# Will this change to a Trainium2 kernel pass its check?

The kernel runs 3 model parts in a row (gemma, jetmoe, whisper) on the 8 cores of one Trainium2 chip. It is written with Tile and Bass and kept as a source tree under src/, which a build step joins into one file. The check builds it, runs it in the instruction-level simulator with the race detector on, and compares the outputs with a reference. The source before the change passes.

## The change

~~~diff
--- a/src/common/arena.py
+++ b/src/common/arena.py
@@ -36,12 +36,12 @@
     def _tag(self, name):
         self.made += 1
         return f"{name}_{self.made}"
-    def tile(self, name, shape, dtype, part=0, parts=1):
+    def tile(self, name, shape, dtype, part=0, parts=1, at=0):
         offset, size = self.at[name]
         step = size // parts // 32 * 32
-        assert size_of(shape, dtype) <= step, (name, shape, step)
+        assert at % 32 == 0 and at + size_of(shape, dtype) <= step, (name, shape, step)
         tag = self._tag(name)
-        return self.pool.tile(list(shape), dtype, name=tag, tag=tag, offset=offset + part * step)
+        return self.pool.tile(list(shape), dtype, name=tag, tag=tag, offset=offset + part * step + at)
     def raw(self, name, offset, shape, dtype):
         tag = self._tag(name)
         return self.pool.tile(list(shape), dtype, name=tag, tag=tag, offset=offset)
--- a/src/common/norms.py
+++ b/src/common/norms.py
@@ -14,12 +14,13 @@
 def layer_norm(nc, consts, stats, x, pieces, out, eps):
     rows = x.shape[0]
     for i, (lo, hi) in enumerate(pieces):
-        nc.vector.bn_stats(out=stats[:, 6 * i : 6 * i + 6], in_=x[:, lo:hi])
+        read = nc.vector.bn_stats(out=stats[:, 6 * i : 6 * i + 6], in_=x[:, lo:hi])
     mean, var, scale = (stats[:, k : k + 1] for k in (18, 19, 20))
     nc.vector.bn_aggr(out=stats[:, 18:20], in_=stats[:, : 6 * len(pieces)])
     nc.vector.tensor_scalar(scale, var, eps, None, op0=ALU.add)
     nc.gpsimd.tensor_tensor(out=scale, in0=scale, in1=consts.neghalf[:rows, :], op=ALU.pow)
     nc.vector.tensor_scalar(out, x, mean, scale, op0=ALU.subtract, op1=ALU.mult)
+    return read
 def pair_sum(nc, arena, consts, bank, part):
     total = arena.bank(bank, [128, 1], F32)
     nc.tensor.matmul(total[:], consts.pair[:], part, start=True, stop=True)
--- a/src/common/reduce.py
+++ b/src/common/reduce.py
@@ -5,11 +5,11 @@
     return min(SPLIT, width - h * SPLIT)
 def parts_of(width, h):
     return [(i, i * STEP, min(STEP, half_width(width, h) - i * STEP)) for i in range(3)]
-def buffers(layer, first, last):
-    return [(f"{layer}_send", 3 * SPLIT * 2, first, last), (f"{layer}_recv", 2 * BLOCKS * SPLIT * 2, first, last)]
+def buffers(layer, first, last, sends=3):
+    return [(f"{layer}_send", sends * SPLIT * 2, first, last), (f"{layer}_recv", 2 * BLOCKS * SPLIT * 2, first, last)]
 class RowSums:
-    def __init__(self, kit, layer, width):
-        self.kit, self.layer, self.width = kit, layer, width
+    def __init__(self, kit, layer, width, sends=3):
+        self.kit, self.layer, self.width, self.sends = kit, layer, width, sends
         self.recv = {}
         for j in range(BLOCKS):
             for h in range(2):
@@ -19,7 +19,7 @@
     def open(self, *others):
         self.kit.exchange.open([*self.recv.values(), *others], len(self.recv) + 2 * len(others))
     def send_tile(self, j, h):
-        return self.kit.arena.tile(f"{self.layer}_send", [P, half_width(self.width, h)], BF16, part=(2 * j + h) % 3, parts=3)
+        return self.kit.arena.tile(f"{self.layer}_send", [P, half_width(self.width, h)], BF16, part=(2 * j + h) % self.sends, parts=self.sends)
     def send(self, j, h, rows):
         self.kit.exchange.scatter(self.recv[j, h][:], rows[:], "R (S p) f -> S (R p) f")
     def fold(self, steps, banks, first=True, last=True):
--- a/src/common/stream.py
+++ b/src/common/stream.py
@@ -1,15 +1,15 @@
 from src.common.order import behind
 from src.common.types import BF16, P
-RING_BYTES = 104 * 1024
+RING_BYTES = 100 * 1024
 class Load:
-    def __init__(self, name, source, chunks, cols, rows=P, parts=None, home=None):
-        self.name, self.chunks, self.cols, self.home = name, chunks, cols, home
+    def __init__(self, name, source, chunks, cols, rows=P, parts=None, home=None, after=None):
+        self.name, self.chunks, self.cols, self.home, self.after = name, chunks, cols, home, after if home else None
         self.parts = parts or [(lambda t: t[:rows], source)]
         self.bytes = chunks * cols * 2
-def blocked(name, w, first, chunks, cols=None, rows=P):
+def blocked(name, w, first, chunks, cols=None, rows=P, **more):
     lo, hi = cols or (0, w.shape[-1])
     source = w[first * rows : (first + chunks) * rows, lo:hi].rearrange("(c p) n -> p c n", p=rows)
-    return Load(name, source, chunks, hi - lo, rows)
+    return Load(name, source, chunks, hi - lo, rows, **more)
 def striped(name, w, first, chunks, cols=None, base=0, count=None, home=None):
     lo, hi = cols or (0, w.shape[-1])
     count = count or w.shape[0] // P
@@ -29,13 +29,15 @@
             self.needs.append(self._before(i))
         assert len({w.name for w in loads}) == len(loads)
         self.done, self.tiles, self.next = set(), {}, 0
-        self.held, self.gate = False, None
+        self.held, self.gate, self.over = False, None, {None}
     def _before(self, i):
         lo, hi = self.place[i]
         return [j for j in range(i) if max(lo, self.place[j][0]) < min(hi, self.place[j][1])]
     def fill(self):
         while not self.held and self.next < len(self.loads) and all(self.loads[j].name in self.done for j in self.needs[self.next]):
             w = self.loads[self.next]
+            if w.after not in self.over:
+                return
             shape, at = [P, w.chunks, w.cols], self.arena.ring_at + self.place[self.next][0]
             t = self.arena.tile(w.home, shape, BF16) if w.home else self.arena.raw(w.name, at, shape, BF16)
             for where, source in w.parts:
@@ -49,6 +51,8 @@
     def resume(self, gate):
         self.held, self.gate = False, gate
         self.fill()
+    def finished(self, layer):
+        self.over.add(layer)
     def take(self, name):
         assert name in self.tiles, f"stream: {name} is not loaded yet"
         return self.tiles[name]
--- a/src/gemma/attention.py
+++ b/src/gemma/attention.py
@@ -6,7 +6,7 @@
 class Attention:
     def __init__(self, kit):
         self.kit = kit
-        self.sums = RowSums(kit, "g_o", D)
+        self.sums = RowSums(kit, "g_o", D, 4)
         self.evac = Evacuate(kit.nc, "av")
         self.s, self.p = {}, {}
     def run(self):
--- a/src/gemma/finish.py
+++ b/src/gemma/finish.py
@@ -5,13 +5,14 @@
 from src.gemma.config import D
 NEXT_D, NEXT_EPS = 2048, 1e-5
 LEAD = 2
-PIECES = [(i, h) for i in range(3) for h in range(2)]
+PIECES = [(0, 0, 640), (1, 0, 512), (0, 640, 1152), (1, 512, 1152)]
 def open_gather(kit):
-    every = {}
-    for k, (i, h) in enumerate(PIECES):
-        lead = LEAD if k == 0 else 0
-        every[i, h] = kit.arena.tile("x3_all", [P, 4, lead + STEP], BF16, part=k, parts=6)
-    kit.exchange.open(list(every.values()))
+    every, at = [], 0
+    for k, (_, lo, hi) in enumerate(PIECES):
+        n = hi - lo + (LEAD if k == 0 else 0)
+        every.append(kit.arena.tile("x3_all", [P, 4, n], BF16, at=at))
+        at += -(-n * 8 // 32) * 32
+    kit.exchange.open(every)
     kit.keep(x3_all=every)
 def finish(kit):
     nc, arena = kit.nc, kit.arena
@@ -30,14 +31,14 @@
     total = norms.pair_sum(nc, arena, kit.consts, 4, small[:, 5:6])
     norms.rstd(nc, kit.consts, small[:, 6:7], total[:], NEXT_D, NEXT_EPS)
     norms.split_float(nc, x3[:, 0:1], x3[:, 1:2], small[:, 6:7])
-    for k, (i, h) in enumerate(PIECES):
+    for k, (h, lo, hi) in enumerate(PIECES):
         lead = LEAD if k == 0 else 0
-        send = x3[64 * h : 64 * h + 64, LEAD + i * STEP - lead : LEAD + (i + 1) * STEP]
-        kit.exchange.gather(kit["x3_all"][i, h][:], send, "R (j p) f -> S (R p) j f", {"j": 4})
+        send = x3[64 * h : 64 * h + 64, LEAD + lo - lead : LEAD + hi]
+        kit.exchange.gather(kit["x3_all"][k][:], send, "R (j p) f -> S (R p) j f", {"j": 4})
     kit.keep(x3=rows)
 def store(kit):
     out = kit.outs[0].rearrange("(j p) d -> p j d", p=P)
-    for (i, h), piece in kit["x3_all"].items():
-        lo = h * SPLIT + i * STEP
-        kit.nc.sync.dma_start(out=out[:, :, lo : lo + STEP], in_=piece[:, :, -STEP:])
+    for (h, lo, hi), piece in zip(PIECES, kit["x3_all"]):
+        first = h * SPLIT + lo
+        kit.nc.sync.dma_start(out=out[:, :, first : first + hi - lo], in_=piece[:, :, lo - hi :])
 
--- a/src/gemma/front.py
+++ b/src/gemma/front.py
@@ -14,15 +14,20 @@
         for t, x in enumerate(kit["g_x"]):
             nc.tensor.transpose(flipped[:, t * P : (t + 1) * P], x[:].rearrange("t (p c) -> t c p", c=DC)[:, c, :], kit.consts.ident[:])
         self.evac.scaled(self.hT[:, c, :], flipped[:], kit["g_ga"][:, c : c + 1])
-    def stats(self, t):
+    def stats(self, step):
         kit, nc = self.kit, self.kit.nc
-        if t == 0:
+        if step == 0:
             kit.keep(g_stats=kit.arena.tile("g_stats", [P, 8], F32), g_diag=kit.arena.tile("g_diag", [P, 4, P], F32))
-        stats, junk = kit["g_stats"], kit.arena.tile("g_junk", [P, D], BF16)
-        total, scale = stats[:, t : t + 1], stats[:, 4 + t : 5 + t]
-        norms.sum_squares(nc, (nc.scalar, nc.vector)[t % 2], junk[:], kit["g_x"][t][:], total)
-        norms.rstd(nc, kit.consts, scale, total, D, EPS)
-        nc.vector.tensor_scalar(kit["g_diag"][:, t, :], kit.consts.ident[:], scale, None, op0=ALU.mult)
+        stats = kit["g_stats"]
+        for t in (2 * (step // 3), 2 * (step // 3) + 1):
+            total, scale = stats[:, t : t + 1], stats[:, 4 + t : 5 + t]
+            if step % 3 == 0:
+                junk = kit.arena.tile("g_junk", [P, D], BF16)
+                norms.sum_squares(nc, (nc.scalar, nc.vector)[t % 2], junk[:], kit["g_x"][t][:], total)
+            elif step % 3 == 1:
+                norms.rstd(nc, kit.consts, scale, total, D, EPS)
+            else:
+                nc.vector.tensor_scalar(kit["g_diag"][:, t, :], kit.consts.ident[:], scale, None, op0=ALU.mult)
     def tables(self):
         kit, nc, arena = self.kit, self.kit.nc, self.kit.arena
         scales = arena.bank(7, [P, 4, P])
--- a/src/gemma/mlp.py
+++ b/src/gemma/mlp.py
@@ -9,12 +9,15 @@
     hidT = arena.tile("g_hidT", [P, FC, 4, CORES, 16], BF16)
     for m0 in range(0, FC, 3):
         banks = [arena.bank(i, [P, CORES, 4, 16]) for i in (0, 1, 2, 3, 5, 6)]
-        order = [(g, i) for g in range(3) for i in range(6)] if m0 == 0 else [(g, i) for i in (0, 3, 1, 4, 2, 5) for g in range(3)]
+        by_piece = [(g, i) for g in range(3) for i in range(6)]
+        order = [(g, i) for i in (0, 3, 1, 4, 2, 5) for g in range(3)] if m0 == 3 else by_piece
         for g, i in order:
             name, m = ("gate", "up")[i // 3], m0 + i % 3
             w = [stream.take(f"g_{name}{g}{half}") for half in range(2)]
             pairs = [(w[k // 3][:, k % 3, m * P : (m + 1) * P], h[g][:, :, k, :]) for k in range(6)]
             last = group(nc, banks[i][:].rearrange("p r j x -> p r (j x)"), pairs, start=g == 0, stop=g == 2)
+            if m0 == 6 and i == 5:
+                stream.free(*[f"g_{n}{g}{half}" for n in ("gate", "up") for half in range(2)])
         if m0 == 0:
             stream.resume(last)
         for i in range(3):
@@ -22,7 +25,6 @@
             nc.scalar.activation(out=act[:], in_=banks[i][:], func=AF.Gelu_apprx_tanh)
             out = hidT[:, m0 + i].rearrange("p j r x -> p r j x")
             nc.vector.tensor_tensor(out, act[:], banks[3 + i][:], op=ALU.mult)
-    stream.free(*[f"g_{n}{g}{half}" for n in ("gate", "up") for g in range(3) for half in range(2)])
     kit.keep(g_hidT=hidT)
 def down(kit):
     nc, arena, stream, hidT = kit.nc, kit.arena, kit.stream, kit["g_hidT"]
@@ -46,5 +48,4 @@
     finish.open_gather(kit)
     kit.fill()
     kit.keep(g_d=sums.fold([(k // 2, k % 2) for k in range(4, 8)], (5, 6, 7), first=False))
-    stream.resume(sums.last)
 
--- a/src/gemma/plan.py
+++ b/src/gemma/plan.py
@@ -33,7 +33,7 @@
     ("g_ga2_bf", SPLIT * 2, "g_qkv", "g_fold"),
     ("g_gm2", SPLIT * 4, "g_up", "g_out"),
     ("g_gm2_bf", SPLIT * 2, "g_qkv", "g_up"),
-    *buffers("g_o", "g_attn", "g_fold"),
+    *buffers("g_o", "g_attn", "g_fold", 4),
     ("g_x2", SPLIT * 4, "g_post", "g_out"),
     ("g_y", SPLIT * 4, "g_post", "g_post"),
     ("g_h2", SPLIT * 2, "g_post", "g_post"),
--- a/src/gemma/qkv.py
+++ b/src/gemma/qkv.py
@@ -3,6 +3,7 @@
 from src.gemma.config import DC, E, T
 from src.gemma.front import Front
 AHEAD = 2
+STATS = (4, 6, 8, 10, 12, 14)
 def project(kit):
     nc, arena, stream = kit.nc, kit.arena, kit.stream
     kit.keep(g_ga=kit.vectors.ready("g_ga", 1.0))
@@ -18,9 +19,9 @@
             front.flip(c)
         if c >= AHEAD:
             products(c - AHEAD)
-        if 4 <= c < 8:
-            front.stats(c - 4)
-        if c == 14:
+        if c in STATS:
+            front.stats(STATS.index(c))
+        if c == 16:
             front.tables()
     stream.free("g_k0", "g_q0", "g_k1", "g_q1")
     kT, qT = (arena.tile(n, [P, 2, T], BF16) for n in ("g_kT", "g_qT"))
--- a/src/gemma/setup.py
+++ b/src/gemma/setup.py
@@ -6,7 +6,7 @@
     nc, x = kit.nc, kit.ins["gemma_x"]
     tiles = [kit.arena.tile(f"g_in{t}", [P, D], BF16) for t in range(4)]
     for t in range(4):
-        nc.sync.dma_start(out=tiles[t][:], in_=x[t * P : (t + 1) * P, :])
+        (nc.sync, nc.scalar)[t % 2].dma_start(out=tiles[t][:], in_=x[t * P : (t + 1) * P, :])
     kit.keep(g_x=tiles)
 def first_loads(kit):
     nc = kit.nc
--- a/src/jetmoe/combine.py
+++ b/src/jetmoe/combine.py
@@ -8,7 +8,7 @@
         self.sums = RowSums(kit, "j", D)
     def piece(self, j, h, banks):
         kit, nc = self.kit, self.kit.nc
-        back, y, extra = kit["j_back"], kit["j_y"], kit.stream.take("j_extra")
+        back, y, extra = kit["j_back"], kit["j_y"], kit.stream.take("j_extra0" if j == 0 else "j_extra1")
         hid, t = kit["j_hid_head" if j == 0 else "j_hid_tail"], slice(j * P, (j + 1) * P)
         own = t if j == 0 else slice((j - 1) * P, j * P)
         pairs = ((back[:, 0, t], y[:, 0]), (hid[:, 1, own], y[:, 1]), (hid[:SB, 0, own], kit.stream.take("j_sd")[:SB, 0]))
@@ -17,7 +17,7 @@
             cols = slice(h * SPLIT + lo, h * SPLIT + lo + width)
             ps = kit.arena.bank(banks[(3 * h + i) % len(banks)], [P, width])
             group(nc, ps[:], [(lhsT, rhs[:, cols]) for lhsT, rhs in pairs])
-            nc.vector.tensor_tensor(send[:, lo : lo + width], ps[:], extra[:, j, cols], op=ALU.add)
+            nc.vector.tensor_tensor(send[:, lo : lo + width], ps[:], extra[:, max(0, j - 1), cols], op=ALU.add)
             if i == 2:
                 self.sums.send(j, h, send)
             yield
@@ -25,11 +25,12 @@
         for h in range(2):
             for _ in self.piece(0, h, (0, 1, 2, 3)):
                 pass
+        self.kit.stream.free("j_extra0")
     def tail(self):
         for j in range(1, BLOCKS):
             for h in range(2):
                 yield from self.piece(j, h, (4, 5))
-        self.kit.stream.free("j_sd", "j_extra")
+        self.kit.stream.free("j_sd", "j_extra1")
     def fold(self, blocks, banks):
         return self.sums.fold([(j, h) for j in blocks for h in range(2)], banks)
 
--- a/src/jetmoe/experts.py
+++ b/src/jetmoe/experts.py
@@ -56,6 +56,8 @@
                 if pending:
                     turn(kit, *pending, evac)
                 pending = (yT, ds)
+        if half == 1:
+            stream.hold()
         stream.free(*[f"j_down{k}" for k in range(first // 2, last // 2)])
     turn(kit, *pending, evac)
 def turn(kit, yT, ds, evac):
--- a/src/jetmoe/gather.py
+++ b/src/jetmoe/gather.py
@@ -1,5 +1,5 @@
 from src.common.matmul import Evacuate, group
-from src.common.reduce import SPLIT, STEP
+from src.common.reduce import SPLIT
 from src.common.types import ALU, BF16, F32, P
 from src.jetmoe.config import D, DC, SLOTS
 class Rows:
@@ -13,16 +13,16 @@
         self.hTe = self.kit.arena.tile("j_hTe", [P, DC, SLOTS], BF16)
         self.evac = Evacuate(self.kit.nc, "va")
         self.kit.keep(j_hTe=self.hTe)
-    def normalize(self, i, half):
-        nc, piece = self.kit.nc, self.kit["x3_all"][i, half]
-        if (i, half) == (0, 0):
+    def normalize(self, k, half, lo, hi):
+        nc, piece = self.kit.nc, self.kit["x3_all"][k]
+        if k == 0:
             nc.vector.tensor_tensor(self.scale[:], piece[:, :, 0], piece[:, :, 1], op=ALU.add)
-        lo = half * SPLIT + i * STEP
-        n = min(STEP, D - lo)
-        first = piece.shape[2] - STEP
+        first, lead = half * SPLIT + lo, piece.shape[2] - (hi - lo)
+        n = min(hi - lo, D - first)
         for j in range(4):
-            nc.vector.tensor_scalar(self.h[:, j, lo : lo + n], piece[:, j, first : first + n], self.scale[:, j : j + 1], None, op0=ALU.mult)
-        return range(lo // P, (lo + n) // P)
+            out, rows = self.h[:, j, first : first + n], piece[:, j, lead : lead + n]
+            nc.vector.tensor_scalar(out, rows, self.scale[:, j : j + 1], None, op0=ALU.mult)
+        return range(first // P, (first + n) // P)
     def gather(self, c):
         kit, nc = self.kit, self.kit.nc
         ps = kit.arena.bank(c % 4, [P, SLOTS])
--- a/src/jetmoe/overflow.py
+++ b/src/jetmoe/overflow.py
@@ -27,8 +27,8 @@
     nc = kit.nc
     count = nc.values_load(kit["j_total"][0:1, 0:1], min_val=0, max_val=T)
     with kit.tc.If(count > SLOTS, preferred_fallthrough_block=False):
-        for piece in pieces:
-            rows.normalize(*piece)
+        for k, piece in enumerate(pieces):
+            rows.normalize(k, *piece)
         for i in range(PASSES):
             one_pass(kit, SLOTS + i * MORE)
 def one_pass(kit, first):
--- a/src/jetmoe/plan.py
+++ b/src/jetmoe/plan.py
@@ -27,22 +27,28 @@
     ("j_hid", FC * SLOTS * 2, "j_up", "j_down"),
     ("j_yT", 2 * 3 * SLOTS * 2, "j_down", "j_down"),
     ("j_y", 2 * D * 2, "j_up", "w_self"),
-    *buffers("j", "j_sum", "w_self"),
+    *buffers("j", "j_down", "w_self"),
     *OVERFLOW,
+    *[(f"j_{n}2{i}", 4 * 512 * 2, "g_out", "j_up") for n in ("gate", "up") for i in range(2)],
     ("x4", SPLIT * 2, "j_out", "w_cross"),
 ]
 COLUMN_GROUPS = ((0, 9), (9, 18), (18, 22))
+HOME = ((2, 0), (2, 1))
 DOWN = ((0, 12), (12, 22))
 def loads(ins, extra):
     gate, up, down, sd = (ins[f"jetmoe_w_{n}"] for n in ("gate", "up", "down", "sd"))
     shared = lambda part: [blocked(f"j_{w}{i}{part}", ins[f"jetmoe_w_{w}"], 8 * i, 8) for i in range(2) for w in ("sg", "su")]
-    out = shared("head")
+    out, ahead = shared("head"), []
     for g, (lo, hi) in enumerate(COLUMN_GROUPS):
         for i in range(4):
-            out += [blocked(f"j_{n}{g}{i}", w[0], 4 * i, 4, (lo * 128, hi * 128)) for n, w in (("gate", gate), ("up", up))]
+            for n, w in (("gate", gate), ("up", up)):
+                at_home = (g, i) in HOME
+                load = blocked(f"j_{n}{g}{i}", w[0], 4 * i, 4, (lo * 128, hi * 128), home=f"j_{n}{g}{i}" if at_home else None, after="gemma")
+                (ahead if at_home else out).append(load)
+    behind = [w.name for w in out].index("j_gate10")
+    out[behind:behind] = ahead
     out += [blocked(f"j_down{i}", down[0], 2 * i, 2) for i in range(FC // 2)]
     out.append(Load("j_sd", sd[:SB, :].rearrange("(c p) n -> p c n", c=1), 1, D, rows=SB))
-    out.append(Load("j_extra", extra[:, :, :], 4, D))
-    out += shared("tail")
-    return out
+    out.append(Load("j_extra0", extra[:, :1, :], 1, D))
+    return out + shared("tail"), Load("j_extra1", extra[:, 1:, :], 3, D)
 
--- a/src/jetmoe/shared.py
+++ b/src/jetmoe/shared.py
@@ -10,8 +10,9 @@
         kit, nc = self.kit, self.kit.nc
         flipped = kit.arena.bank(4 + c % 2, [P, T], BF16)
         for j in range(4):
-            nc.tensor.transpose(flipped[:, j * P : (j + 1) * P], self.h[:, j, c * P : (c + 1) * P], kit.consts.ident[:])
+            last = nc.tensor.transpose(flipped[:, j * P : (j + 1) * P], self.h[:, j, c * P : (c + 1) * P], kit.consts.ident[:])
         self.evac.scaled(self.hT[:, c, :], flipped[:], kit["j_gm"][:, c : c + 1])
+        return last
     def hidden(self, part, lo, hi, banks):
         kit, nc, arena, stream = self.kit, self.kit.nc, self.kit.arena, self.kit.stream
         n = hi - lo
--- a/src/schedule.py
+++ b/src/schedule.py
@@ -21,14 +21,15 @@
 STAGES = ["setup", *plan.STAGES, *moe_plan.STAGES, *whisper_plan.STAGES, "end"]
 HANDOVER = [
     ("x3", (2 + 1152) * 2, "g_out", "j_out"),
-    ("x3_all", 6 * 3104, "g_down", "j_shared"),
+    ("x3_all", 18464, "g_down", "j_shared"),
     ("x4_all", 4 * 2048 * 2, "w_cross", "w_cross"),
 ]
 def all_buffers():
     return consts.BUFFERS + plan.BUFFERS + moe_plan.BUFFERS + whisper_plan.BUFFERS + HANDOVER
 def all_loads(ins, extra):
     whisper = whisper_plan.loads(ins)
-    return plan.loads(ins, whisper[:2]) + moe_plan.loads(ins, extra) + whisper[2:]
+    moe, late = moe_plan.loads(ins, extra)
+    return plan.loads(ins, whisper[:2]) + moe + whisper[2:5] + [late] + whisper[5:]
 def run(tc, ctx, ins, outs):
     nc = tc.nc
     arena = Arena(tc, ctx, STAGES, all_buffers(), RING_BYTES)
@@ -73,17 +74,20 @@
     overflow.overflow(kit, rows, finish.PIECES)
     rows.start()
     side = Shared(kit, rows.h)
-    for i, half in finish.PIECES:
-        for c in rows.normalize(i, half):
+    for k, piece in enumerate(finish.PIECES):
+        for c in rows.normalize(k, *piece):
             rows.gather(c)
-            side.turn(c)
+            last = side.turn(c)
+    kit.stream.finished("gemma")
+    kit.stream.resume(last)
     finish.store(kit)
     for _ in side.hidden("head", 0, P, (6, 7)):
         pass
     experts.up(kit)
-    experts.down(kit)
     combine = Combine(kit)
     combine.sums.open(*whisper_setup.self_buffers(kit))
+    whisper_setup.bias_rows(kit)
+    experts.down(kit)
     combine.head()
     kit.filler = side.hidden("tail", P, 4 * P, (0, 1))
     kit.fill(2)
@@ -91,7 +95,6 @@
     kit.fill(2)
     kit.fill()
     kit.nc.scalar.preload_act_table(AF.Exp)
-    whisper_setup.bias_rows(kit)
     kit.filler = combine.tail()
     return combine
 def whisper(kit, combine):
--- a/src/whisper/plan.py
+++ b/src/whisper/plan.py
@@ -8,7 +8,7 @@
     *[(f"w_{n}_bf", DC * 2, "g_qkv", "g_down") for n in (*COLUMNS, *RAGGED, "b_up")],
     *[(f"w_{n}", DC * 4, "g_down", "w_mlp") for n in (*COLUMNS, *RAGGED[1:], "b_up")],
     ("w_b_ck", 12, "g_attn", "g_out"),
-    *[(f"w_{n}", D * 2, "j_out", "w_mlp") for n in ROWS],
+    *[(f"w_{n}", D * 2, "j_down", "w_mlp") for n in ROWS],
     ("w_mask", N * 4, "g_down", "w_self"),
     ("w_wck", DC * HC * 2, "g_front", "g_out"),
     ("w_wcv", DC * HC * 2, "g_front", "g_out"),
@@ -16,7 +16,7 @@
     ("w_memT", DC * FRAMES, "g_attn", "g_out"),
     ("w_cK", HEADS * FRAMES * 2, "g_qkv", "w_cross"),
     ("w_cV", 6 * HEADS * 65 * 2, "g_qkv", "w_cross"),
-    ("w_x", D * 2, "j_sum", "w_self"),
+    ("w_x", D * 2, "j_down", "w_self"),
     ("w_stats", 3 * 6 * 4 + 32, "w_self", "w_mlp"),
     ("w_hn", D * 2, "w_self", "w_mlp"),
     ("w_hT", DC * N * 2, "w_self", "w_mlp"),
@@ -28,9 +28,9 @@
     ("w_pT", HEADS * N * 2, "w_self", "w_self"),
     ("w_small", 4 * HEADS * 4, "w_self", "w_self"),
     ("w_mixT", 3 * N * 2, "w_self", "w_self"),
-    ("w_mixT_all", 8 * 3 * N * 2, "j_sum", "w_self"),
+    ("w_mixT_all", 8 * 3 * N * 2, "j_down", "w_self"),
     ("w_y", 2 * 160 * 2, "w_self", "w_co"),
-    ("w_y_all", D * 2, "j_sum", "w_self"),
+    ("w_y_all", D * 2, "j_down", "w_self"),
     ("w_xa", D * 4, "w_self", "w_self"),
     ("w_x5", D * 4, "w_self", "w_cross"),
     ("w_xc", D * 4, "w_cross", "w_co"),
--- a/src/whisper/rows.py
+++ b/src/whisper/rows.py
@@ -5,7 +5,8 @@
 def normed_turned(kit, x, gain, bias, fill=0):
     nc, arena = kit.nc, kit.arena
     hn = arena.tile("w_hn", [N, D], BF16)
-    norms.layer_norm(nc, kit.consts, arena.tile("w_stats", [N, 26], F32), x, PIECES, hn[:], EPS)
+    read = norms.layer_norm(nc, kit.consts, arena.tile("w_stats", [N, 26], F32), x, PIECES, hn[:], EPS)
+    kit.keep(w_stats_read=read)
     kit.fill(fill)
     return turned(kit, "w_hT", hn[:], kit[bias], kit[gain])
 def turned(kit, name, rows, bias, gain=None):
--- a/src/whisper/self_attn.py
+++ b/src/whisper/self_attn.py
@@ -6,6 +6,7 @@
     nc, arena, stream = kit.nc, kit.arena, kit.stream
     x = kit["w_x"][:N, :]
     hT = rows.normed_turned(kit, x, "w_g_a", "w_b_a", fill=4)
+    kit.stream.resume(kit["w_stats_read"])
     kit.keep(w_xa=rows.plus_bias(kit, "w_xa", x, "w_b_o"))
     qT = rows.heads(kit, "w_qT", stream.take("w_q"), hT, kit["w_b_q"], 1)
     kT = rows.heads(kit, "w_kT", stream.take("w_k"), hT, kit["w_b_k"], 2)
~~~

## Review

The diff adds an after gate, a finished method and another hold to the weight stream. How does the ring in src/common/stream.py place loads, what does fill wait for, and what do hold and resume do to the order of the loads?

~~~text
$ cat -n src/common/stream.py | sed -n '1,60p'
1	from src.common.order import behind
2	from src.common.types import BF16, P
3	RING_BYTES = 104 * 1024
4	class Load:
5	    def __init__(self, name, source, chunks, cols, rows=P, parts=None, home=None):
6	        self.name, self.chunks, self.cols, self.home = name, chunks, cols, home
7	        self.parts = parts or [(lambda t: t[:rows], source)]
8	        self.bytes = chunks * cols * 2
9	def blocked(name, w, first, chunks, cols=None, rows=P):
10	    lo, hi = cols or (0, w.shape[-1])
11	    source = w[first * rows : (first + chunks) * rows, lo:hi].rearrange("(c p) n -> p c n", p=rows)
12	    return Load(name, source, chunks, hi - lo, rows)
13	def striped(name, w, first, chunks, cols=None, base=0, count=None, home=None):
14	    lo, hi = cols or (0, w.shape[-1])
15	    count = count or w.shape[0] // P
16	    source = w[base : base + P * count, lo:hi].rearrange("(p c) n -> p c n", p=P)[:, first : first + chunks, :]
17	    return Load(name, source, chunks, hi - lo, home=home)
18	class Stream:
19	    def __init__(self, tc, arena, loads):
20	        self.tc, self.nc, self.arena, self.loads = tc, tc.nc, arena, loads
21	        self.place, self.needs = [], []
22	        at = 0
23	        for i, w in enumerate(loads):
24	            if at + w.bytes > RING_BYTES:
25	                at = 0
26	            size = 0 if w.home else -(-w.bytes // 32) * 32
27	            self.place.append((at, at + size))
28	            at += size
29	            self.needs.append(self._before(i))
30	        assert len({w.name for w in loads}) == len(loads)
31	        self.done, self.tiles, self.next = set(), {}, 0
32	        self.held, self.gate = False, None
33	    def _before(self, i):
34	        lo, hi = self.place[i]
35	        return [j for j in range(i) if max(lo, self.place[j][0]) < min(hi, self.place[j][1])]
36	    def fill(self):
37	        while not self.held and self.next < len(self.loads) and all(self.loads[j].name in self.done for j in self.needs[self.next]):
38	            w = self.loads[self.next]
39	            shape, at = [P, w.chunks, w.cols], self.arena.ring_at + self.place[self.next][0]
40	            t = self.arena.tile(w.home, shape, BF16) if w.home else self.arena.raw(w.name, at, shape, BF16)
41	            for where, source in w.parts:
42	                load = self.nc.sync.dma_start(out=where(t), in_=source)
43	                if self.gate is not None:
44	                    behind(self.tc, load, self.gate, "weights wait for an exchange")
45	            self.tiles[w.name] = t
46	            self.next += 1
47	    def hold(self):
48	        self.held = True
49	    def resume(self, gate):
50	        self.held, self.gate = False, gate
51	        self.fill()
52	    def take(self, name):
53	        assert name in self.tiles, f"stream: {name} is not loaded yet"
54	        return self.tiles[name]
55	    def free(self, *names):
56	        self.done.update(names)
57	        self.fill()
~~~

The lines show that a ring load waits for done names of overlapping earlier loads, that hold stops fill, and that a home load has an empty ring range but still can wrap the cursor at line 24. The diff places home tiles and offset tiles through the arena; how does src/common/arena.py place buffers, and does it refuse an overflow?

~~~text
$ cat -n src/common/arena.py | sed -n '1,60p'
1	import random
2	from concourse import bass
3	from src.common.types import BF16, F32, P, size_of
4	SBUF_BYTES = 207 * 1024
5	BANK_BYTES = 2048
6	BANKS = 8
7	def place_in_order(buffers, start):
8	    placed, at, top = [], {}, start
9	    for name, size, first, last in buffers:
10	        size = -(-size // 32) * 32
11	        offset = start
12	        for lo, hi in sorted((o, o + s) for o, s, f, l in placed if f <= last and first <= l):
13	            if offset + size <= lo:
14	                break
15	            offset = max(offset, hi)
16	        placed.append((offset, size, first, last))
17	        at[name], top = (offset, size), max(top, offset + size)
18	    return at, top
19	def lay_out(buffers, start, limit):
20	    assert len({b[0] for b in buffers}) == len(buffers) and all(b[2] <= b[3] for b in buffers)
21	    chance = random.Random(1)
22	    for spread in range(400):
23	        order = sorted(buffers, key=lambda b: -b[1] * (1 + chance.random() * spread / 100))
24	        at, top = place_in_order(order, start)
25	        if top <= limit:
26	            return at
27	    raise AssertionError(f"arena: the buffers do not fit ({top} > {limit})")
28	class Arena:
29	    def __init__(self, tc, ctx, stages, buffers, ring_bytes):
30	        index = {s: i for i, s in enumerate(stages)}
31	        self.ring_at = 0
32	        self.at = lay_out([(n, b, index[f], index[l]) for n, b, f, l in buffers], ring_bytes, SBUF_BYTES)
33	        self.pool = ctx.enter_context(tc.tile_pool(name="arena", bufs=1))
34	        self.psum = ctx.enter_context(tc.tile_pool(name="banks", bufs=1, space=bass.MemoryType.PSUM))
35	        self.made = 0
36	    def _tag(self, name):
37	        self.made += 1
38	        return f"{name}_{self.made}"
39	    def tile(self, name, shape, dtype, part=0, parts=1):
40	        offset, size = self.at[name]
41	        step = size // parts // 32 * 32
42	        assert size_of(shape, dtype) <= step, (name, shape, step)
43	        tag = self._tag(name)
44	        return self.pool.tile(list(shape), dtype, name=tag, tag=tag, offset=offset + part * step)
45	    def raw(self, name, offset, shape, dtype):
46	        tag = self._tag(name)
47	        return self.pool.tile(list(shape), dtype, name=tag, tag=tag, offset=offset)
48	    def bank(self, i, shape=(P, 512), dtype=F32, banks=1):
49	        assert size_of(shape, dtype) <= banks * BANK_BYTES and i + banks <= BANKS
50	        tag = self._tag(f"bank{i}")
51	        return self.psum.tile(list(shape), dtype, name=tag, tag=tag, offset=i * BANK_BYTES)
~~~

Beside the arena, the diff adds finished and resume to src/schedule.py and moves bias_rows and experts.down. In what order are the stages issued there?

~~~text
$ cat -n src/schedule.py | sed -n '1,80p'
1	from src.common import consts
2	from src.common.arena import Arena
3	from src.common.consts import Consts
4	from src.common.exchange import Exchange
5	from src.common.kit import Kit
6	from src.common.stream import RING_BYTES, Stream
7	from src.common.types import AF, BF16, P
8	from src.common.vectors import Vectors
9	from src.gemma import finish, mlp, plan, post, qkv, setup
10	from src.gemma.attention import Attention
11	from src.jetmoe import experts, overflow, routing
12	from src.jetmoe import finish as moe_finish
13	from src.jetmoe import plan as moe_plan
14	from src.jetmoe.combine import Combine
15	from src.jetmoe.gather import Rows
16	from src.jetmoe.shared import Shared
17	from src.whisper import cross_attn, memory, self_attn
18	from src.whisper import mlp as whisper_mlp
19	from src.whisper import plan as whisper_plan
20	from src.whisper import setup as whisper_setup
21	STAGES = ["setup", *plan.STAGES, *moe_plan.STAGES, *whisper_plan.STAGES, "end"]
22	HANDOVER = [
23	    ("x3", (2 + 1152) * 2, "g_out", "j_out"),
24	    ("x3_all", 6 * 3104, "g_down", "j_shared"),
25	    ("x4_all", 4 * 2048 * 2, "w_cross", "w_cross"),
26	]
27	def all_buffers():
28	    return consts.BUFFERS + plan.BUFFERS + moe_plan.BUFFERS + whisper_plan.BUFFERS + HANDOVER
29	def all_loads(ins, extra):
30	    whisper = whisper_plan.loads(ins)
31	    return plan.loads(ins, whisper[:2]) + moe_plan.loads(ins, extra) + whisper[2:]
32	def run(tc, ctx, ins, outs):
33	    nc = tc.nc
34	    arena = Arena(tc, ctx, STAGES, all_buffers(), RING_BYTES)
35	    extra = nc.dram_tensor("extra", [P, 4, 2048], BF16)
36	    stream = Stream(tc, arena, all_loads(ins, extra))
37	    kit = Kit(tc, nc, ins, outs, arena, Consts(nc, arena), stream, Exchange(tc), Vectors(nc, arena))
38	    kit.keep(j_extra=extra)
39	    with tc.manual_schedule():
40	        gemma(kit)
41	        whisper(kit, jetmoe(kit))
42	        kit.exchange.close()
43	def gemma(kit):
44	    setup.load_x(kit)
45	    setup.first_loads(kit)
46	    kit.stream.fill()
47	    setup.load_own(kit)
48	    kit.consts.finish()
49	    setup.masks(kit)
50	    qkv.project(kit)
51	    kit.keep(w_banks=(4, 7))
52	    kit.filler = memory.steps(kit)
53	    whisper_setup.load_first(kit)
54	    kit.fill()
55	    setup.late_loads(kit)
56	    routing.load(kit)
57	    whisper_setup.early(kit)
58	    Attention(kit).run()
59	    post.after_attention(kit)
60	    kit.fill(3)
61	    routing.route(kit)
62	    whisper_setup.load(kit)
63	    kit.keep(g_gm2=kit.vectors.ready("g_gm2", 1.0))
64	    overflow.clear(kit)
65	    kit.keep(w_banks=(0, 1))
66	    mlp.up(kit)
67	    whisper_setup.constants(kit)
68	    mlp.down(kit)
69	    finish.finish(kit)
70	    kit.fill(99)
71	def jetmoe(kit):
72	    rows = Rows(kit)
73	    overflow.overflow(kit, rows, finish.PIECES)
74	    rows.start()
75	    side = Shared(kit, rows.h)
76	    for i, half in finish.PIECES:
77	        for c in rows.normalize(i, half):
78	            rows.gather(c)
79	            side.turn(c)
80	    finish.store(kit)
~~~

The arena lets buffers share bytes when their stage spans do not meet and asserts the fit; the gemma stages end at finish, and jetmoe starts with Rows and overflow. The change holds the stream inside experts.down, so which loads have been freed and filled when that hold falls, in src/jetmoe/experts.py?

~~~text
$ cat -n src/jetmoe/experts.py | sed -n '8,75p'
8	        self.kit, self.count, self.used = kit, count, 0
9	    def next(self):
10	        self.used += 1
11	        return self.kit.arena.bank((self.used - 1) % self.count, [P, UNIT, SLOTS])
12	def unit_product(kit, acc, weights, moving, first, last):
13	    weight, blocks, end = weights
14	    for m in range(blocks):
15	        for k in range(first, last):
16	            start = k == 0 and m == 0
17	            kit.nc.tensor.matmul(acc[:, m, :], weight(m, k), moving(k), start=start, stop=k == end, skip_group_check=True)
18	def up(kit):
19	    nc, arena, stream, hTe = kit.nc, kit.arena, kit.stream, kit["j_hTe"]
20	    hid = arena.tile("j_hid", [P, FC, SLOTS], BF16)
21	    y = arena.tile("j_y", [P, 2, D], BF16)
22	    nc.gpsimd.dma_start(out=y[REST:, 1, :], in_=kit.ins["jetmoe_w_sd"][SB:, :])
23	    kit.keep(j_hid=hid, j_y=y)
24	    banks, n = Banks(kit, 8), 0
25	    for g, (lo, hi) in enumerate(COLUMN_GROUPS):
26	        units = [range(f, min(f + UNIT, hi)) for f in range(lo, hi, UNIT)]
27	        acc = [[banks.next() for _ in range(2)] for _ in units]
28	        for half in range(2):
29	            names = [[f"j_{w}{g}{2 * half + i}" for i in range(2)] for w in ("gate", "up")]
30	            w = [[stream.take(name) for name in pair] for pair in names]
31	            for u, fs in enumerate(units):
32	                for i in range(2):
33	                    block = lambda m, k: w[i][k % 8 // 4][:, k % 4, (fs[0] - lo + m) * P : (fs[0] - lo + m + 1) * P]
34	                    unit_product(kit, acc[u][i], (block, len(fs), DC - 1), lambda k: hTe[:, k, :], 8 * half, 8 * half + 8)
35	                if half == 1:
36	                    act = arena.tile("j_act", [P, UNIT, SLOTS], BF16, part=n % 4, parts=4)
37	                    nc.scalar.activation(out=act[:, : len(fs), :], in_=acc[u][0][:, : len(fs), :], func=AF.Silu)
38	                    nc.vector.tensor_tensor(hid[:, fs[0] : fs[-1] + 1, :], act[:, : len(fs), :], acc[u][1][:, : len(fs), :], op=ALU.mult)
39	                    n += 1
40	            stream.free(*names[0], *names[1])
41	def down(kit):
42	    nc, arena, stream, hid = kit.nc, kit.arena, kit.stream, kit["j_hid"]
43	    units = [range(d, min(d + UNIT, DC)) for d in range(0, DC, UNIT)]
44	    banks = Banks(kit, 6)
45	    acc = [banks.next() for _ in units]
46	    evac = Evacuate(nc, "va")
47	    pending = None
48	    for half, (first, last) in enumerate(DOWN):
49	        w = {k: stream.take(f"j_down{k // 2}") for k in range(first, last)}
50	        for u, ds in enumerate(units):
51	            block = lambda m, k: w[k][:, k % 2, (ds[0] + m) * P : (ds[0] + m + 1) * P]
52	            unit_product(kit, acc[u], (block, len(ds), FC - 1), lambda k: hid[:, k, :], first, last)
53	            if half == 1:
54	                yT = arena.tile("j_yT", [P, UNIT, SLOTS], BF16, part=u % 2, parts=2)
55	                evac.copy(yT[:, : len(ds), :], acc[u][:, : len(ds), :])
56	                if pending:
57	                    turn(kit, *pending, evac)
58	                pending = (yT, ds)
59	        stream.free(*[f"j_down{k}" for k in range(first // 2, last // 2)])
60	    turn(kit, *pending, evac)
61	def turn(kit, yT, ds, evac):
62	    nc, y, n = kit.nc, kit["j_y"], len(ds) * P
63	    for k, rows in ((0, P), (1, REST)):
64	        flipped = kit.arena.bank(6 + k, [P, n], BF16)
65	        for m in range(len(ds)):
66	            nc.tensor.transpose(flipped[:rows, m * P : (m + 1) * P], yT[:, m, k * P : k * P + rows], kit.consts.ident[:])
67	        evac.copy(y[:rows, k, ds[0] * P : ds[0] * P + n], flipped[:rows])
~~~

Next to the expert loop, src/jetmoe/plan.py in the diff moves loads to home buffers and splits j_extra. What are the buffers, their stage spans and the sizes of the shared loads that set the ring offsets?

~~~text
$ cat -n src/jetmoe/plan.py | sed -n '1,50p'
1	from src.common.reduce import SPLIT, buffers
2	from src.common.stream import Load, blocked
3	from src.jetmoe.config import D, DC, FC, SB, SLOTS, T
4	from src.jetmoe.overflow import BUFFERS as OVERFLOW
5	STAGES = ["j_over", "j_gather", "j_shared", "j_up", "j_down", "j_sum", "j_out"]
6	BUFFERS = [
7	    ("j_gates", 16, "g_up", "j_over"),
8	    ("j_place", 16, "g_up", "j_over"),
9	    ("j_total", 32, "g_up", "j_over"),
10	    ("j_gates_bf", 8, "setup", "g_up"),
11	    ("j_route", 32 * 4, "g_up", "g_up"),
12	    ("j_count", 64, "g_up", "g_up"),
13	    ("j_tri", 512, "g_up", "g_up"),
14	    ("j_iota", SLOTS * 4, "g_up", "g_up"),
15	    ("j_pick", 4 * SLOTS * 2, "g_up", "j_gather"),
16	    ("j_weigh", 4 * SLOTS * 2, "g_up", "g_up"),
17	    ("j_back", 2 * T * 2, "g_up", "w_self"),
18	    ("j_gm", DC * 4, "g_up", "j_shared"),
19	    ("j_gm_bf", DC * 2, "setup", "g_up"),
20	    ("j_scale", 16, "j_over", "j_gather"),
21	    ("j_h", 4 * D * 2, "j_over", "j_shared"),
22	    ("j_hTe", DC * SLOTS * 2, "j_gather", "j_up"),
23	    ("j_hT", DC * T * 2, "j_gather", "j_out"),
24	    ("j_act", 4 * 1024, "j_shared", "j_out"),
25	    ("j_hid_head", 2 * 128 * 2, "j_shared", "j_sum"),
26	    ("j_hid_tail", 2 * 384 * 2, "j_sum", "w_self"),
27	    ("j_hid", FC * SLOTS * 2, "j_up", "j_down"),
28	    ("j_yT", 2 * 3 * SLOTS * 2, "j_down", "j_down"),
29	    ("j_y", 2 * D * 2, "j_up", "w_self"),
30	    *buffers("j", "j_sum", "w_self"),
31	    *OVERFLOW,
32	    ("x4", SPLIT * 2, "j_out", "w_cross"),
33	]
34	COLUMN_GROUPS = ((0, 9), (9, 18), (18, 22))
35	DOWN = ((0, 12), (12, 22))
36	def loads(ins, extra):
37	    gate, up, down, sd = (ins[f"jetmoe_w_{n}"] for n in ("gate", "up", "down", "sd"))
38	    shared = lambda part: [blocked(f"j_{w}{i}{part}", ins[f"jetmoe_w_{w}"], 8 * i, 8) for i in range(2) for w in ("sg", "su")]
39	    out = shared("head")
40	    for g, (lo, hi) in enumerate(COLUMN_GROUPS):
41	        for i in range(4):
42	            out += [blocked(f"j_{n}{g}{i}", w[0], 4 * i, 4, (lo * 128, hi * 128)) for n, w in (("gate", gate), ("up", up))]
43	    out += [blocked(f"j_down{i}", down[0], 2 * i, 2) for i in range(FC // 2)]
44	    out.append(Load("j_sd", sd[:SB, :].rearrange("(c p) n -> p c n", c=1), 1, D, rows=SB))
45	    out.append(Load("j_extra", extra[:, :, :], 4, D))
46	    out += shared("tail")
47	    return out
~~~

The diff slices the whisper loads as two, three and the rest, with the late j_extra1 load between, in src/schedule.py. What are the names, sizes and order of these loads, which decide when j_extra1 can enter the ring?

~~~text
$ cat -n src/whisper/plan.py | sed -n '1,75p'
1	from src.common.stream import Load, blocked, striped
2	from src.whisper.config import D, DC, FC, FRAMES, HC, HEADS, N
3	STAGES = ["w_self", "w_cross", "w_co", "w_mlp"]
4	COLUMNS = ("g_a", "b_a", "g_c", "b_c", "g_m", "b_m", "b_cv")
5	RAGGED = ("b_ck", "b_q", "b_k", "b_v", "b_cq")
6	ROWS = ("b_o", "b_co", "b_down")
7	BUFFERS = [
8	    *[(f"w_{n}_bf", DC * 2, "g_qkv", "g_down") for n in (*COLUMNS, *RAGGED, "b_up")],
9	    *[(f"w_{n}", DC * 4, "g_down", "w_mlp") for n in (*COLUMNS, *RAGGED[1:], "b_up")],
10	    ("w_b_ck", 12, "g_attn", "g_out"),
11	    *[(f"w_{n}", D * 2, "j_out", "w_mlp") for n in ROWS],
12	    ("w_mask", N * 4, "g_down", "w_self"),
13	    ("w_wck", DC * HC * 2, "g_front", "g_out"),
14	    ("w_wcv", DC * HC * 2, "g_front", "g_out"),
15	    ("w_frames", 3 * D * 2, "g_qkv", "g_post"),
16	    ("w_memT", DC * FRAMES, "g_attn", "g_out"),
17	    ("w_cK", HEADS * FRAMES * 2, "g_qkv", "w_cross"),
18	    ("w_cV", 6 * HEADS * 65 * 2, "g_qkv", "w_cross"),
19	    ("w_x", D * 2, "j_sum", "w_self"),
20	    ("w_stats", 3 * 6 * 4 + 32, "w_self", "w_mlp"),
21	    ("w_hn", D * 2, "w_self", "w_mlp"),
22	    ("w_hT", DC * N * 2, "w_self", "w_mlp"),
23	    ("w_qT", 3 * N * 2, "w_self", "w_self"),
24	    ("w_kT", 3 * N * 2, "w_self", "w_self"),
25	    ("w_v", HC * 2, "w_self", "w_self"),
26	    ("w_s", 2 * HEADS * N * 4, "w_self", "w_self"),
27	    ("w_p", HEADS * N * 2, "w_self", "w_self"),
28	    ("w_pT", HEADS * N * 2, "w_self", "w_self"),
29	    ("w_small", 4 * HEADS * 4, "w_self", "w_self"),
30	    ("w_mixT", 3 * N * 2, "w_self", "w_self"),
31	    ("w_mixT_all", 8 * 3 * N * 2, "j_sum", "w_self"),
32	    ("w_y", 2 * 160 * 2, "w_self", "w_co"),
33	    ("w_y_all", D * 2, "j_sum", "w_self"),
34	    ("w_xa", D * 4, "w_self", "w_self"),
35	    ("w_x5", D * 4, "w_self", "w_cross"),
36	    ("w_xc", D * 4, "w_cross", "w_co"),
37	    ("w_cq", HEADS * N * 2, "w_cross", "w_cross"),
38	    ("w_cpT", 2 * 6 * N * 2, "w_cross", "w_cross"),
39	    ("w_om", 340 * 2, "w_cross", "w_cross"),
40	    ("w_om_all", 8 * 340 * 2, "w_cross", "w_co"),
41	    ("w_merge", 6 * 8 * HEADS * 4, "w_co", "w_co"),
42	    ("w_part", 8 * HC * 4, "w_co", "w_co"),
43	    ("w_mix", D * 2, "w_co", "w_co"),
44	    ("w_mixT2", DC * N * 2, "w_co", "w_co"),
45	    ("w_y2_all", D * 2, "w_cross", "w_co"),
46	    ("w_x6", D * 4, "w_co", "w_mlp"),
47	    ("w_xm", D * 4, "w_mlp", "w_mlp"),
48	    ("w_hidT", FC * N * 2, "w_mlp", "w_mlp"),
49	    ("w_ysend", D * 2, "w_mlp", "w_mlp"),
50	    ("w_yrecv", D * 2, "w_cross", "w_mlp"),
51	    ("w_ysum", D * 2, "w_mlp", "w_mlp"),
52	    ("w_y3_all", D * 2, "w_cross", "w_mlp"),
53	    ("w_end", D * 2, "w_mlp", "w_mlp"),
54	]
55	def loads(ins):
56	    w = {n: ins[f"whisper_w_{n}"] for n in ("q", "k", "v", "o", "cq", "ck", "cv", "co", "up", "down")}
57	    out = [striped(f"w_{n}", w[n], 0, DC, home=f"w_w{n}") for n in ("ck", "cv")]
58	    out += [striped(f"w_{n}", w[n], 0, DC) for n in ("q", "k", "v")]
59	    groups = w["o"].rearrange("(g r) n -> g r n", g=4)
60	    parts = [(lambda t, g=g: t[:, 3 * g : 3 * g + 2], groups[g, :256, :].rearrange("(m p) n -> p m n", p=128)) for g in range(4)]
61	    parts += [(lambda t, g=g: t[:64, 3 * g + 2], groups[g, 256:, :]) for g in range(4)]
62	    out.append(Load("w_o", None, 12, 160, parts=parts))
63	    out += [striped(f"w_{n}", w[n], 0, DC) for n in ("cq", "co")]
64	    out += [striped(f"w_up{i}", w["up"], 5 * i, 5) for i in range(2)]
65	    out += [blocked(f"w_down{i}", w["down"], 3 * i, (3, 2)[i]) for i in range(2)]
66	    return out
~~~

The ring cursor at the start of the jetmoe loads depends on the gemma loads, and the changed plan passes whisper's first two loads there. What are the gemma loads, sizes, homes and stages in src/gemma/plan.py?

~~~text
$ cat -n src/gemma/plan.py | sed -n '1,80p'
1	from src.common.reduce import SPLIT, STEP, buffers
2	from src.common.stream import blocked, striped
3	from src.gemma.config import D, DC, FC, T
4	STAGES = ["g_front", "g_qkv", "g_attn", "g_fold", "g_post", "g_up", "g_down", "g_out"]
5	BUFFERS = [
6	    *[(f"g_in{t}", D * 2, "setup", "g_front") for t in range(4)],
7	    ("g_junk", D * 2, "g_front", "g_front"),
8	    ("g_stats", 64, "g_front", "g_qkv"),
9	    ("g_scale_row", T * 4, "g_front", "g_front"),
10	    ("g_diag", 4 * 128 * 4, "g_front", "g_front"),
11	    ("g_hT", DC * T * 2, "g_front", "g_qkv"),
12	    ("g_cos", T * 2, "setup", "g_front"),
13	    ("g_sin", T * 2, "setup", "g_front"),
14	    ("g_cosT", T * 4, "g_front", "g_qkv"),
15	    ("g_sinT", T * 4, "g_front", "g_qkv"),
16	    ("g_rope", 4 * T * 4, "g_qkv", "g_qkv"),
17	    ("g_qT", 2 * T * 2, "g_qkv", "g_attn"),
18	    ("g_kT", 2 * T * 2, "g_qkv", "g_attn"),
19	    ("g_v", 4 * 256 * 2, "g_qkv", "g_attn"),
20	    ("g_near", 128 * 4, "setup", "g_attn"),
21	    ("g_far", 128 * 4, "setup", "g_attn"),
22	    ("g_tanh", 2 * 384 * 4, "g_attn", "g_attn"),
23	    ("g_p", 2 * 384 * 2, "g_attn", "g_attn"),
24	    ("g_pT", 2 * 384 * 2, "g_attn", "g_attn"),
25	    ("g_small", 4 * 32, "g_attn", "g_attn"),
26	    ("g_mixT", 4 * 2 * 128 * 2, "g_attn", "g_attn"),
27	    ("g_own", SPLIT * 2, "setup", "g_post"),
28	    ("g_ga", DC * 4, "g_front", "g_front"),
29	    ("g_ga_bf", DC * 2, "setup", "g_front"),
30	    ("g_gm", DC * 4, "g_fold", "g_post"),
31	    ("g_gm_bf", DC * 2, "g_qkv", "g_fold"),
32	    ("g_ga2", SPLIT * 4, "g_fold", "g_post"),
33	    ("g_ga2_bf", SPLIT * 2, "g_qkv", "g_fold"),
34	    ("g_gm2", SPLIT * 4, "g_up", "g_out"),
35	    ("g_gm2_bf", SPLIT * 2, "g_qkv", "g_up"),
36	    *buffers("g_o", "g_attn", "g_fold"),
37	    ("g_x2", SPLIT * 4, "g_post", "g_out"),
38	    ("g_y", SPLIT * 4, "g_post", "g_post"),
39	    ("g_h2", SPLIT * 2, "g_post", "g_post"),
40	    ("g_post", 96, "g_post", "g_post"),
41	    ("g_hsend", DC * 64 * 2, "g_post", "g_up"),
42	    ("g_h2T", DC * T * 2, "g_fold", "g_up"),
43	    ("g_gelu", 3 * T * 2, "g_up", "g_up"),
44	    ("g_hidT", FC * T * 2, "g_up", "g_down"),
45	    *buffers("g_d", "g_down", "g_down"),
46	    ("g_y2", SPLIT * 4, "g_out", "g_out"),
47	    ("g_end", 96, "g_out", "g_out"),
48	    ("g_endjunk", STEP * 2, "g_out", "g_out"),
49	]
50	def loads(ins, memory):
51	    w = {n: ins[f"gemma_w_{n}"] for n in ("q", "k", "v", "o", "gate", "up", "down")}
52	    out = [striped(f"g_{n}{i}", w[n], 9 * i, 9) for i in range(2) for n in ("k", "q")]
53	    out += [striped(f"g_v{i}", w["v"], 9 * i, 9) for i in range(2)]
54	    out += [blocked(f"g_o{i}", w["o"], 0, 2, (SPLIT * i, SPLIT * i + SPLIT)) for i in range(2)]
55	    out += memory
56	    for g in range(3):
57	        for h in range(2):
58	            out += [striped(f"g_{n}{g}{h}", w[n], 3 * g, 3, base=h * SPLIT, count=9) for n in ("gate", "up")]
59	    out += [blocked(f"g_down{i}", w["down"], 3 * i, 3) for i in range(3)]
60	    return out
~~~

The load lists show gemma, jetmoe and whisper sizes apart from constants such as SB, SLOTS and the shared widths, and put five whisper loads before j_extra1. Which values do the config files set?

~~~text
$ grep -rnE '^(D|DC|E|T|FC|SB|SLOTS|REST|N|HC|HEADS|SPLIT|STEP|UNIT|FRAMES|MORE|PASSES|BLOCKS|[A-Z, ]+) = [^\[]|\.hold\(|\.resume\(|exchange\.open\(|"j_s[gu]|jetmoe_w_s' src
src/jetmoe/experts.py:5:UNIT = 3
src/jetmoe/experts.py:22:    nc.gpsimd.dma_start(out=y[REST:, 1, :], in_=kit.ins["jetmoe_w_sd"][SB:, :])
src/jetmoe/config.py:1:T, D, HIDDEN, SHARED = 512, 2048, 2816, 1408
src/jetmoe/config.py:2:DC = D // 128
src/jetmoe/config.py:3:FC = HIDDEN // 128
src/jetmoe/config.py:4:SLOTS = 160
src/jetmoe/config.py:5:REST = SLOTS - 128
src/jetmoe/config.py:6:SU = SHARED // 8
src/jetmoe/config.py:7:SB = SU - (128 - REST)
src/jetmoe/config.py:8:ALL = ("core_a", "core_b", "hbm")
src/jetmoe/config.py:9:SHARDS = {
src/jetmoe/config.py:13:    "jetmoe_w_sg": (None, ALL),
src/jetmoe/config.py:14:    "jetmoe_w_su": (None, ALL),
src/jetmoe/config.py:15:    "jetmoe_w_sd": (ALL, None),
src/jetmoe/overflow.py:5:PASSES = 4
src/jetmoe/overflow.py:6:MORE = (T - SLOTS) // PASSES
src/jetmoe/plan.py:5:STAGES = ["j_over", "j_gather", "j_shared", "j_up", "j_down", "j_sum", "j_out"]
src/jetmoe/plan.py:25:    ("j_hid_head", 2 * 128 * 2, "j_shared", "j_sum"),
src/jetmoe/plan.py:26:    ("j_hid_tail", 2 * 384 * 2, "j_sum", "w_self"),
src/jetmoe/plan.py:30:    *buffers("j", "j_sum", "w_self"),
src/jetmoe/plan.py:35:DOWN = ((0, 12), (12, 22))
src/whisper/config.py:1:N, D, HEADS, E, FRAMES = 96, 1280, 5, 64, 768
src/whisper/config.py:2:DC = D // 128
src/whisper/config.py:3:HC = HEADS * E
src/whisper/config.py:4:FC = 5120 // 8 // 128
src/whisper/config.py:5:EPS, SCALE = 1e-5, 0.125
src/whisper/config.py:6:PIECES = ((0, 512), (512, 1024), (1024, 1280))
src/whisper/config.py:7:ALL = ("core_a", "core_b", "hbm")
src/whisper/config.py:8:PAIR = ("core_a", "core_b")
src/whisper/config.py:9:SHARDS = {
src/whisper/setup.py:44:    kit.exchange.open([kit[n] for n in names], len(names) + 1)
src/whisper/plan.py:4:COLUMNS = ("g_a", "b_a", "g_c", "b_c", "g_m", "b_m", "b_cv")
src/whisper/plan.py:5:RAGGED = ("b_ck", "b_q", "b_k", "b_v", "b_cq")
src/whisper/plan.py:6:ROWS = ("b_o", "b_co", "b_down")
src/whisper/plan.py:19:    ("w_x", D * 2, "j_sum", "w_self"),
src/whisper/plan.py:31:    ("w_mixT_all", 8 * 3 * N * 2, "j_sum", "w_self"),
src/whisper/plan.py:33:    ("w_y_all", D * 2, "j_sum", "w_self"),
src/whisper/memory.py:4:HALF = FRAMES // 2
src/gemma/config.py:1:T, D, E, HIDDEN = 512, 2304, 256, 9216
src/gemma/config.py:2:DC = D // 128
(69 lines in all)
~~~

The diff drops the resume at the end of mlp.down and moves the free in mlp.up. Where does src/gemma/mlp.py hold, resume and free, relative to the exchange that opens x3_all?

~~~text
$ cat -n src/gemma/mlp.py | sed -n '1,52p'
1	from src.common.matmul import Evacuate, group
2	from src.common.reduce import SPLIT, RowSums, parts_of
3	from src.common.types import AF, ALU, BF16, CORES, P
4	from src.gemma import finish
5	from src.gemma.config import D, FC, T
6	def up(kit):
7	    nc, arena, stream = kit.nc, kit.arena, kit.stream
8	    h = kit["g_h2T"]
9	    hidT = arena.tile("g_hidT", [P, FC, 4, CORES, 16], BF16)
10	    for m0 in range(0, FC, 3):
11	        banks = [arena.bank(i, [P, CORES, 4, 16]) for i in (0, 1, 2, 3, 5, 6)]
12	        order = [(g, i) for g in range(3) for i in range(6)] if m0 == 0 else [(g, i) for i in (0, 3, 1, 4, 2, 5) for g in range(3)]
13	        for g, i in order:
14	            name, m = ("gate", "up")[i // 3], m0 + i % 3
15	            w = [stream.take(f"g_{name}{g}{half}") for half in range(2)]
16	            pairs = [(w[k // 3][:, k % 3, m * P : (m + 1) * P], h[g][:, :, k, :]) for k in range(6)]
17	            last = group(nc, banks[i][:].rearrange("p r j x -> p r (j x)"), pairs, start=g == 0, stop=g == 2)
18	        if m0 == 0:
19	            stream.resume(last)
20	        for i in range(3):
21	            act = arena.tile("g_gelu", [P, CORES, 4, 16], BF16, part=i, parts=3)
22	            nc.scalar.activation(out=act[:], in_=banks[i][:], func=AF.Gelu_apprx_tanh)
23	            out = hidT[:, m0 + i].rearrange("p j r x -> p r j x")
24	            nc.vector.tensor_tensor(out, act[:], banks[3 + i][:], op=ALU.mult)
25	    stream.free(*[f"g_{n}{g}{half}" for n in ("gate", "up") for g in range(3) for half in range(2)])
26	    kit.keep(g_hidT=hidT)
27	def down(kit):
28	    nc, arena, stream, hidT = kit.nc, kit.arena, kit.stream, kit["g_hidT"]
29	    sums = RowSums(kit, "g_d", D)
30	    evac = Evacuate(nc, "av")
31	    w = [stream.take(f"g_down{i}") for i in range(3)]
32	    sums.open()
33	    for j, h in [(j, h) for j in range(4) for h in range(2)]:
34	        send = sums.send_tile(j, h)
35	        for i, lo, width in parts_of(D, h):
36	            ps = arena.bank((3 * h + i) % 4, [P, width])
37	            lhsT = [hidT[:, k, j].rearrange("p r x -> p (r x)") for k in range(FC)]
38	            at = slice(h * SPLIT + lo, h * SPLIT + lo + width)
39	            group(nc, ps[:], [(lhsT[k], w[k // 3][:, k % 3, at]) for k in range(FC)])
40	            evac.copy(send[:, lo : lo + width], ps[:])
41	        sums.send(j, h, send)
42	        if (j, h) == (3, 0):
43	            sums.fold([(k // 2, k % 2) for k in range(4)], (5, 6, 7), last=False)
44	    stream.hold()
45	    stream.free(*[f"g_down{i}" for i in range(3)])
46	    finish.open_gather(kit)
47	    kit.fill()
48	    kit.keep(g_d=sums.fold([(k // 2, k % 2) for k in range(4, 8)], (5, 6, 7), first=False))
49	    stream.resume(sums.last)
~~~

The diff opens j_recv and the whisper buffers before experts.down and gathers four pieces in place of six. How does src/common/exchange.py count, open and order those transfers?

~~~text
$ cat -n src/common/exchange.py | sed -n '1,80p'
1	from src.common.types import CORES
2	GROUPS = [list(range(CORES))]
3	class Exchange:
4	    def __init__(self, tc):
5	        self.tc, self.context, self.cc, self.used = tc, None, None, 0
6	    def open(self, outs, sems=None):
7	        self.close()
8	        sems = len(outs) if sems is None else sems
9	        self.context = self.tc.collective(replica_groups=GROUPS, shared_outs=[o[:] for o in outs], sems=sems)
10	        self.cc, self.used = self.context.__enter__(), 0
11	    def close(self):
12	        if self.context is not None:
13	            self.context.__exit__(None, None, None)
14	            self.context = None
15	    def _sem(self):
16	        self.used += 1
17	        return self.cc.sems[self.used - 1]
18	    def scatter(self, recv, send, pattern):
19	        sem = self._sem()
20	        inc = self.cc.remote_dma_broadcast_einops(recv, send, remote_sem=sem, rearrange=pattern, sizes={"S": CORES})
21	        self.cc.wait_inc(sem, inc, acquire=[recv])
22	    def gather(self, recv, send, pattern, sizes=None):
23	        sem = self._sem()
24	        inc = self.cc.remote_dma_broadcast_einops(recv, send, remote_sem=sem, repeat=pattern, sizes=sizes or {})
25	        self.cc.wait_inc(sem, inc, acquire=[recv])
~~~

The mlp lines show that the stream stays held through finish and overflow now, and SB is 176 minus 96, or 80. A shared load has 8 chunks of SU = 176 columns, so it takes 8 times 176 times 2, or 2816 bytes. Does src/jetmoe/overflow.py take stream tiles, use ring bytes, or write the extra DRAM tensor in a way the held stream disturbs?

~~~text
$ cat -n src/jetmoe/overflow.py | sed -n '1,75p'
1	from concourse import bass
2	from src.common.matmul import group
3	from src.common.types import AF, ALU, BF16, F32, P
4	from src.jetmoe.config import D, DC, FC, SLOTS, T
5	PASSES = 4
6	MORE = (T - SLOTS) // PASSES
7	BUFFERS = [
8	    ("o_zero", D * 2, "g_up", "g_up"),
9	    ("o_sum", 4 * P * 2, "j_over", "j_over"),
10	    ("o_iota", MORE * 4, "j_over", "j_over"),
11	    ("o_pick", 4 * MORE * 2, "j_over", "j_over"),
12	    ("o_weigh", 4 * MORE * 2, "j_over", "j_over"),
13	    ("o_back", T * 2, "j_over", "j_over"),
14	    ("o_hT", DC * MORE * 2, "j_over", "j_over"),
15	    ("o_hid", FC * MORE * 2, "j_over", "j_over"),
16	    ("o_w", FC * P * 2, "j_over", "j_over"),
17	    ("o_act", MORE * 2, "j_over", "j_over"),
18	    ("o_yT", MORE * 2, "j_over", "j_over"),
19	    ("o_y", P * 2, "j_over", "j_over"),
20	]
21	def clear(kit):
22	    zero = kit.arena.tile("o_zero", [P, D], BF16)
23	    kit.nc.gpsimd.memset(zero[:], 0.0)
24	    for j in range(4):
25	        kit.nc.gpsimd.dma_start(out=kit["j_extra"][:, j, :], in_=zero[:])
26	def overflow(kit, rows, pieces):
27	    nc = kit.nc
28	    count = nc.values_load(kit["j_total"][0:1, 0:1], min_val=0, max_val=T)
29	    with kit.tc.If(count > SLOTS, preferred_fallthrough_block=False):
30	        for piece in pieces:
31	            rows.normalize(*piece)
32	        for i in range(PASSES):
33	            one_pass(kit, SLOTS + i * MORE)
34	def one_pass(kit, first):
35	    back = routes(kit, first)
36	    outputs(kit, hidden(kit), back)
37	def routes(kit, first):
38	    nc, arena, place, gates, h = kit.nc, kit.arena, kit["j_place"], kit["j_gates"], kit["j_h"]
39	    iota = arena.tile("o_iota", [P, MORE], F32)
40	    nc.gpsimd.iota(iota[:], pattern=[[1, MORE]], base=first, channel_multiplier=0, allow_small_or_imprecise_dtypes=True)
41	    pick, weigh = (arena.tile(n, [P, 4, MORE], BF16) for n in ("o_pick", "o_weigh"))
42	    for j in range(4):
43	        nc.vector.tensor_scalar(pick[:, j, :], iota[:], place[:, j : j + 1], None, op0=ALU.is_equal)
44	        nc.vector.tensor_scalar(weigh[:, j, :], pick[:, j, :], gates[:, j : j + 1], None, op0=ALU.mult)
45	    back = arena.tile("o_back", [P, T], BF16)
46	    flipped = arena.bank(0, [P, T], BF16)
47	    for j in range(4):
48	        nc.tensor.transpose(flipped[:MORE, j * P : (j + 1) * P], weigh[:, j, :], kit.consts.ident[:])
49	    nc.vector.tensor_copy(out=back[:MORE, :], in_=flipped[:MORE, :])
50	    hT = arena.tile("o_hT", [P, DC, MORE], BF16)
51	    for c in range(DC):
52	        ps = arena.bank(2 + c % 2, [P, MORE])
53	        group(nc, ps[:], [(h[:, j, c * P : (c + 1) * P], pick[:, j, :]) for j in range(4)])
54	        nc.vector.tensor_scalar(hT[:, c, :], ps[:], kit["j_gm"][:, c : c + 1], None, op0=ALU.mult)
55	    kit.keep(o_hT=hT)
56	    return back
57	def hidden(kit):
58	    nc, arena, tc, hT = kit.nc, kit.arena, kit.tc, kit["o_hT"]
59	    hid = arena.tile("o_hid", [P, FC, MORE], BF16)
60	    sources = [kit.ins[f"jetmoe_w_{n}"][0] for n in ("gate", "up")]
61	    with tc.For_i(0, FC, 1) as f:
62	        banks = []
63	        for i, source in enumerate(sources):
64	            w = arena.tile("o_w", [P, DC, P], BF16)
65	            nc.sync.dma_start(out=w[:], in_=source[:, bass.ds(f * P, P)].rearrange("(c p) n -> p c n", p=P))
66	            ps = arena.bank(i, [P, MORE])
67	            group(nc, ps[:], [(w[:, c, :], hT[:, c, :]) for c in range(DC)])
68	            banks.append(ps)
69	        act = arena.tile("o_act", [P, MORE], BF16)
70	        nc.scalar.activation(out=act[:], in_=banks[0][:], func=AF.Silu)
71	        nc.vector.tensor_tensor(hid[:, bass.ds(f, 1), :].rearrange("p a n -> p (a n)"), act[:], banks[1][:], op=ALU.mult)
72	    return hid
73	def outputs(kit, hid, back):
74	    nc, arena, tc, ident = kit.nc, kit.arena, kit.tc, kit.consts.ident
75	    source = kit.ins["jetmoe_w_down"][0]
~~~

The diff also calls bias_rows and self_buffers before experts.down. Which tiles and engines do these functions in src/whisper/setup.py use, and does any of them precede its new stage span?

~~~text
$ cat -n src/whisper/setup.py | sed -n '1,70p'
1	from src.common.types import ALU, BF16, CORES, F32, P
2	from src.whisper.config import D, DC, FC, HC, HEADS, N
3	from src.whisper.plan import COLUMNS, RAGGED, ROWS
4	def load(kit):
5	    v, ins = kit.vectors, kit.ins
6	    for n in RAGGED[1:]:
7	        v.blocks(f"w_{n}", ins[f"whisper_{n}"], 3, 64)
8	    for n in COLUMNS:
9	        v.columns(f"w_{n}", ins[f"whisper_{n}"], DC)
10	    v.blocks("w_b_up", ins["whisper_b_up"], FC)
11	def load_first(kit):
12	    kit.vectors.blocks(f"w_{RAGGED[0]}", kit.ins[f"whisper_{RAGGED[0]}"], 3, 64)
13	def early(kit):
14	    kit.keep(w_b_ck=kit.vectors.ready("w_b_ck"))
15	def constants(kit):
16	    kit.keep(**{f"w_{n}": kit.vectors.ready(f"w_{n}") for n in (*COLUMNS, *RAGGED[1:], "b_up")})
17	    mask = kit.arena.tile("w_mask", [N, N], F32)
18	    kit.nc.gpsimd.memset(mask[:], 0.0)
19	    kit.nc.gpsimd.affine_select(out=mask[:], in_=mask[:], compare_op=ALU.is_ge, fill=-1e9, base=0, pattern=[[-1, N]], channel_multiplier=1)
20	    kit.keep(w_mask=mask)
21	def bias_rows(kit):
22	    for n in ROWS:
23	        t = kit.arena.tile(f"w_{n}", [N, D], BF16)
24	        kit.nc.gpsimd.dma_start(out=t[:], in_=kit.ins[f"whisper_{n}"][:].partition_broadcast(N))
25	        kit.keep(**{f"w_{n}": t})
26	def self_buffers(kit):
27	    arena = kit.arena
28	    kit.keep(
29	        w_x=arena.tile("w_x", [P, D], BF16),
30	        w_mixT_all=arena.tile("w_mixT_all", [P, CORES, 3 * N], BF16),
31	        w_y_all=arena.tile("w_y_all", [N, CORES, 160], BF16),
32	    )
33	    return kit["w_x"], kit["w_mixT_all"], kit["w_y_all"]
34	def open_cross(kit):
35	    arena = kit.arena
36	    kit.keep(
37	        x4_all=arena.tile("x4_all", [P, 4, 2048], BF16),
38	        w_om_all=arena.tile("w_om_all", [N, CORES, 3 * HEADS + HC], BF16),
39	        w_y2_all=arena.tile("w_y2_all", [N, CORES, 160], BF16),
40	        w_yrecv=arena.tile("w_yrecv", [P, D], BF16),
41	        w_y3_all=arena.tile("w_y3_all", [P, D], BF16),
42	    )
43	    names = ("x4_all", "w_om_all", "w_y2_all", "w_yrecv", "w_y3_all")
44	    kit.exchange.open([kit[n] for n in names], len(names) + 1)
~~~

The last lines show that overflow loads o_w itself and takes no stream tile in lines 21 to 75, and that bias_rows issues gpsimd DMAs into tiles whose span now starts at j_down. The arena fit, the collective library and the lines beyond those read stay open; does the check pass with them?

## Verdict

1. The change shrinks the ring to 102400 bytes, homes four loads, splits j_extra, regroups the x3 gather and moves holds and opens.
2. Ring overlap: stream.py:33-37 still waits for every overlapping earlier name. Home loads have empty ranges, and the buffers of the four new ones span g_out to j_up.
3. Missing load: this weighs most, because combine takes j_extra1 while the stream is held. With the printed sizes, j_down5 lies at 75776-83968, j_extra1 at 63232-75520 over j_down3 and j_down4, and w_o ends at 79360. Freeing the first DOWN half therefore lets all loads through w_o be issued before the hold. w_cq, at 79360-85760, needs j_down6 and comes after the resume.
4. Cycle: each resume gate is issued before the loads behind it. Overflow (overflow.py:57-72) loads its own weights, so the held stream does not starve it.
5. x3_all: 5152 + 4096 + 4096 + 5120 = 18464 bytes, the exact size. Four sems match four gathers, and the piece edges are multiples of 128.
6. Earlier open: j_send, j_recv, w_x, w_mixT_all, w_y_all and the bias rows start at j_down. exchange.py:7 closes the older collective first.
7. j_extra index: max(0, j - 1) reads block j in both tiles, and clear and overflow precede both loads.
8. Open: whether lay_out finds a fit (likely, with 109568 bytes above the ring), the library's collective semaphores, the qkv banks, and the source of the early gemma hold. They are weighed as small risks.

Forecast: passes.

## The check

~~~text
tile_stack_gemma_jetmoe_whisper.py: 39 modules, 1770 lines
Relative error of output 0 in the simulator: 6.087e-03
Relative error of output 1 in the simulator: 7.199e-03
Relative error of output 2 in the simulator: 8.683e-03
1 passed
~~~

## What the pass rests on

The check passed, so the fit, the semaphores and the other open points held. The place of j_extra1 weighed most: does the kernel still build if this load comes after the last whisper load, beyond what the hold in experts.down lets through?

The slot after whisper[2:5] lets j_extra1 be issued when the first DOWN half is freed, before stream.hold(). Put last, it stands behind w_up1, whose ring range 83072-89472 (63232 + 3840 + 6400 + 3200 + 6400 = 83072) meets j_down6 at 83968-92160. j_down6 is freed only after the hold, so fill stops at w_up1. The filler combine.tail() then takes j_extra1 in normed_turned's fill, before the resume in self_attn.py, and the assert in Stream.take should raise.

~~~diff
--- a/src/schedule.py
+++ b/src/schedule.py
@@ -29,7 +29,7 @@
 def all_loads(ins, extra):
     whisper = whisper_plan.loads(ins)
     moe, late = moe_plan.loads(ins, extra)
-    return plan.loads(ins, whisper[:2]) + moe + whisper[2:5] + [late] + whisper[5:]
+    return plan.loads(ins, whisper[:2]) + moe + whisper[2:] + [late]
 def run(tc, ctx, ins, outs):
     nc = tc.nc
     arena = Arena(tc, ctx, STAGES, all_buffers(), RING_BYTES)
~~~

The build should be refused by the Python assertion "stream: j_extra1 is not loaded yet", raised from Combine.piece through kit.fill in normed_turned; the simulator should never run.

~~~text
tile_stack_gemma_jetmoe_whisper.py: 39 modules, 1770 lines
src/main.py:10: in tile_stack_gemma_jetmoe_whisper_kernel
src/schedule.py:42: in schedule__run
src/schedule.py:101: in schedule__whisper
src/whisper/self_attn.py:42: in whisper_self_attn__attend
src/whisper/self_attn.py:8: in whisper_self_attn__project
src/whisper/rows.py:10: in whisper_rows__normed_turned
src/common/kit.py:22: in fill
src/jetmoe/combine.py:32: in tail
src/jetmoe/combine.py:11: in piece
src/common/stream.py:57: in take
E   AssertionError: stream: j_extra1 is not loaded yet
1 failed
~~~

## Why

The changed kernel passed with all three outputs compared. In src/schedule.py, j_extra1 stands after whisper[2:5], so by the ring sizes Stream.fill issues it when the first DOWN half is freed, before stream.hold() in src/jetmoe/experts.py. Moved to the end of the list, it stood behind w_up1, which waits for j_down6, and the build stopped: combine.tail(), run by the fill in normed_turned before the new resume in src/whisper/self_attn.py, hit the assertion "stream: j_extra1 is not loaded yet". The runs do not isolate the home buffers, the four-piece gather or the earlier exchange open.

To carry away: Stream.fill takes loads in list order and issues none while held, so a tile taken during a hold was available here where fill had reached it beforehand.

Read before the verdict: src/common/stream.py:1-60, src/common/arena.py:1-60, src/schedule.py:1-80, src/jetmoe/experts.py:8-75, src/jetmoe/plan.py:1-50, src/whisper/plan.py:1-75, src/gemma/plan.py:1-80, src/gemma/mlp.py:1-52, src/common/exchange.py:1-80, src/jetmoe/overflow.py:1-75, src/whisper/setup.py:1-70.
